# Will this change to a Trainium2 kernel pass its check?

The kernel runs 3 model parts in a row (swinl, vae, smol135) on the 8 cores of one Trainium2 chip. It is written with Tile and Bass and kept as a source tree under src/, which a build step joins into one file. The check builds it, runs it in the instruction-level simulator with the race detector on, and compares the outputs with a reference. The source before the change passes.

## The change

~~~diff
--- a/src/swinl/attn.py
+++ b/src/swinl/attn.py
@@ -41,6 +41,8 @@
     jobs = [(2 * t + j, k, 256 * k + 128 * t) for k in range(3) for t in range(2)]
     jobs += [(4, k, 768 + 128 * (k % 2)) for k in ((0, 1), (2,))[j]]
     for tile, k, col in jobs:
+        if j and p == 5 and col >= 512:
+            ps, col = m.bank[7][:].bitcast(BF16), col - 512
         i = P.transpose(out=ps[:, col : col + 128], in_=s.p[:, UNITS * (p % 3) + tile, 128 * k : 128 * k + 128], identity=m.c.eye)
     i.then_inc(l.pe, 1)
 def evacuate(m, l, p, at, j, dve=False):
@@ -49,12 +51,8 @@
     if p >= 4:
         q.wait_ge(l.pe, at.pe + PE[f"O{(p - 4) // 2}"])
     q.wait_ge(l.pe, at.pe + PE[f"{'TU'[j]}{p}"])
-    cols = slice(0, (1024, 896)[j])
-    if j and p == 5:
-        if not act:
-            q.wait_ge(l.act, at.act + ACT["F5"])
-        cols = slice(0, 448) if act else slice(448, 896)
-    out, ps = s.pt[:, p % 4, j, cols], m.bank[4 + j][:].bitcast(BF16)[:, cols]
+    n, first = ((1024, 896)[j], 0) if j == 0 or p < 5 else ((512, 0) if act else (384, 512))
+    out, ps = s.pt[:, p % 4, j, first : first + n], m.bank[7 if dve else 4 + j][:].bitcast(BF16)[:, 0:n]
     if act:
         q.activation(out=out, in_=ps, func=COPY).then_inc(l.act, 1)
     else:
~~~

## Review

The diff moves three or so transposes of pair 5, half 1 into bank 7 and drops a wait on F5 in evacuate. In the file of both hunks, what else names bank 7?

~~~text
$ cat -n src/swinl/attn.py | sed -n '1,80p'
1	from src.common.api import ALU, BF16, COPY, EXP, LN, X, ds
2	from src.common.stream import landed
3	from src.swinl import plan
4	from src.swinl.config import ACT, DVE, ON_ACT, PE, UNITS
5	def unit(m, u):
6	    return m.bank[u % 4][:, 0:320]
7	def scores(m, l, u, at):
8	    s, P, p, j = m.s, m.nc.tensor, u // UNITS, u % UNITS
9	    g, t = p // 2, j // 2
10	    if j == 0:
11	        P.wait_ge(l.pool, at.pool + p + 1)
12	        P.wait_ge(l.act, at.act + ACT[f"k{g}"])
13	        if p % 2 == 0:
14	            landed(P, m.rings[0], *plan.BIAS[g])
15	    if u >= 4:
16	        P.wait_ge(l.act, at.act + ACT[f"X{u - 4}"])
17	    ps = unit(m, u)
18	    parts = ((ps, 2 * p + j % 2),) if t < 2 else ((ps[0:64], 2 * p), (ps[64:128], 2 * p + 1))
19	    for out, h in parts:
20	        n = 128 if t < 2 else 64
21	        P.matmul(out, lhsT=m.c.flip[:, 0:n], rhs=s.bias[g][:, h % 4, 256 - 128 * t : 576 - 128 * t], start=True, stop=False)
22	        i = P.matmul(out, lhsT=s.qz[:, g, h % 4, 128 * t : 128 * t + n], rhs=s.kt[:, g, :], start=False, stop=True)
23	    i.then_inc(l.pe, 1)
24	def maximum(m, l, u, at):
25	    s, V = m.s, m.nc.vector
26	    V.wait_ge(l.pe, at.pe + PE[f"S{u}"])
27	    V.tensor_reduce(out=s.mx[:, u : u + 1], in_=unit(m, u), axis=X, op=ALU.max, negate=True).then_inc(l.dve, 1)
28	def exp(m, l, u, at):
29	    s, S, p = m.s, m.nc.scalar, u // UNITS
30	    if p >= 3 and u % UNITS == 0:
31	        S.wait_ge(l.pe, at.pe + max(PE[f"T{p - 3}"], PE[f"U{p - 3}"]))
32	    S.wait_ge(l.dve, at.dve + DVE[f"M{u}"])
33	    S.activation(out=s.p[:, u % 15, 0:320], in_=unit(m, u), func=EXP, bias=s.mx[:, u : u + 1]).then_inc(l.act, 1)
34	def flip(m, l, p, at, j):
35	    s, P = m.s, m.nc.tensor
36	    P.wait_ge(l.act, at.act + ACT[f"X{UNITS * p + 4}"])
37	    before = f"{'EF'[j]}{p - 1}"
38	    if p:
39	        P.wait_ge(*((l.act, at.act + ACT[before]) if before in ACT else (l.dve, at.dve + DVE[before])))
40	    ps = m.bank[4 + j][:].bitcast(BF16)
41	    jobs = [(2 * t + j, k, 256 * k + 128 * t) for k in range(3) for t in range(2)]
42	    jobs += [(4, k, 768 + 128 * (k % 2)) for k in ((0, 1), (2,))[j]]
43	    for tile, k, col in jobs:
44	        i = P.transpose(out=ps[:, col : col + 128], in_=s.p[:, UNITS * (p % 3) + tile, 128 * k : 128 * k + 128], identity=m.c.eye)
45	    i.then_inc(l.pe, 1)
46	def evacuate(m, l, p, at, j, dve=False):
47	    s, act = m.s, j == 1 and p in ON_ACT and not dve
48	    q = m.nc.scalar if act else m.nc.vector
49	    if p >= 4:
50	        q.wait_ge(l.pe, at.pe + PE[f"O{(p - 4) // 2}"])
51	    q.wait_ge(l.pe, at.pe + PE[f"{'TU'[j]}{p}"])
52	    cols = slice(0, (1024, 896)[j])
53	    if j and p == 5:
54	        if not act:
55	            q.wait_ge(l.act, at.act + ACT["F5"])
56	        cols = slice(0, 448) if act else slice(448, 896)
57	    out, ps = s.pt[:, p % 4, j, cols], m.bank[4 + j][:].bitcast(BF16)[:, cols]
58	    if act:
59	        q.activation(out=out, in_=ps, func=COPY).then_inc(l.act, 1)
60	    else:
61	        q.tensor_copy(out, ps).then_inc(l.dve, 1)
62	def mix(m, l, g, at):
63	    s, P = m.s, m.nc.tensor
64	    for name in (f"E{2 * g}", f"E{2 * g + 1}", f"F{2 * g}", f"{'G' if g == 2 else 'F'}{2 * g + 1}", *(("v0", "v1", "v2") if g == 0 else (f"N{g - 1}",))):
65	        P.wait_ge(*((l.act, at.act + ACT[name]) if name in ACT else (l.dve, at.dve + DVE[name])))
66	    for k in range(3):
67	        for i in range(4):
68	            pt, j, h = s.pt[:, (2 * g + i // 2) % 4], i % 2, 4 * g + i
69	            c = 768 + 128 * (k % 2) + 64 * j
70	            for bank, lhs in ((6, s.v[:, k, 32 * h : 32 * h + 32]), (7, m.c.ones[:, 0:32])):
71	                out = m.bank[bank][32 * i : 32 * i + 32, :]
72	                P.matmul(out[:, 0:256], lhsT=lhs, rhs=pt[:, j, 256 * k : 256 * k + 256], start=k == 0, stop=k == 2, skip_group_check=True)
73	                last = P.matmul(out[:, 256:320], lhsT=lhs, rhs=pt[:, k // 2, c : c + 64], start=False, stop=k == 2, skip_group_check=True)
74	    last.then_inc(l.pe, 1)
75	def log(m, l, g, at):
76	    m.nc.scalar.wait_ge(l.pe, at.pe + PE[f"O{g}"])
77	    m.nc.scalar.activation(out=m.s.ln[:], in_=m.bank[7][:, 0:320], func=LN).then_inc(l.act, 1)
78	def reciprocal(m, l, g, at):
79	    s, S = m.s, m.nc.scalar
80	    S.wait_ge(l.act, at.act + ACT[f"L{g}"])
~~~

Lines 34-61 and 64 show pair 5, half 1 split between F5 and G5, and line 64 waits on G5 in place of F5 for g=2. Hazards: mix(2) may read pt before F5 finishes; bank 7 may be overwritten before log(1) reads it at line 77; mix(2) may write bank 7 too early. ACT, DVE, PE and ON_ACT come from config (line 4). In what order are F5, L1, N1, G5 counted?

~~~text
$ cat -n src/swinl/config.py | sed -n '1,60p'
1	D, WINDOW, OWN, HEADS, HEAD = 768, 320, 160, 12, 32
2	FEATS = 6
3	TILES = ((0, 128), (1, 128), (2, 64))
4	HIDDEN = 24
5	SCALE, EPS = 0.176776695, 1e-5
6	PAIRS, UNITS = 6, 5
7	PE_ORDER = (
8	    "Q0 K0 Q1 K1 S0 S1 S2 S3 S4 S5 S6 S7 T0 U0 S8 S9 Q2 S10 S11 S12 V1 U1 S13 T1 S14 S15 S16 K2 S17 U2 V0 T2 S18 V2 S19 S20 O0 "
9	    "T3 S21 U3 S22 S23 S24 O1 S25 S26 S27 S28 S29 T4 U4 T5 U5 O2"
10	).split()
11	DVE_ORDER = (
12	    "q0 q1 M0 M1 M2 M3 M4 M5 M6 M7 E0 F0 M8 M9 q2 M10 M11 M12 v1 F1 E1 M13 M14 M15 M16 M17 F2 v0 E2 M18 v2 M19 M20 E3 N0 C0 "
13	    "M21 M22 M23 M24 M25 M26 N1 C1 M27 M28 M29 E4 E5 G5 N2 C2"
14	).split()
15	ACT_ORDER = (
16	    "k0 k1 X0 X1 X2 X3 X4 X5 X6 X7 X8 X9 X10 X11 X12 X13 X14 k2 X15 X16 X17 X18 X19 X20 L0 R0 F3 X21 X22 X23 L1 R1 X24 X25 X26 "
17	    "X27 X28 X29 F4 F5 L2 R2"
18	).split()
19	PE, DVE, ACT = ({name: n + 1 for n, name in enumerate(order)} for order in (PE_ORDER, DVE_ORDER, ACT_ORDER))
20	ON_ACT = (3, 4, 5)
21	PROJECT_BANK = {"Q0": 7, "K0": 6, "Q1": 7, "K1": 6, "Q2": 7, "V1": 6, "K2": 7, "V0": 6, "V2": 7}
22	BANK_BEFORE = {"Q1": "q0", "K1": "k0", "Q2": "q1", "V1": "k1", "K2": "q2", "V0": "v1", "V2": "k2"}
~~~

The read of attn.py lines 1-80 showed that evacuate picks its engine by j, p, ON_ACT and dve, but showed no caller. Who calls evacuate, flip, mix, log and reciprocal, and where else is bank 7 named in src/?

~~~text
$ grep -rnE 'evacuate|flip\(|mix\(|log\(|reciprocal\(|bank\[|\bbank\b|dve=True' src
src/swinl/ln2.py:6:    ps = lambda k, c: m.bank[2 * k + c][:80, 0:384]
src/swinl/ln2.py:15:        V.reciprocal(rs, s.rs2[:80, k : k + 1]).then_inc(l.dve, 1)
src/swinl/ln2.py:22:    spot = lambda f: m.bank[4 + f // 3][:].bitcast(BF16)[:, 160 * (f % 3) : 160 * (f % 3) + 160]
src/swinl/mlp.py:11:        ps, cols = m.bank[2 * k + c][:80, 0:384], slice(384 * c, 384 * c + 384)
src/swinl/mlp.py:22:        out = m.bank[6 + f // 3][:, 160 * (f % 3) : 160 * (f % 3) + 160]
src/swinl/mlp.py:30:            out = m.bank[6 + f // 3][:, 160 * (f % 3) + 80 * k : 160 * (f % 3) + 80 * k + 80]
src/swinl/mlp.py:45:        ps = m.bank[UP[u % 4]][:, 0:160]
src/swinl/front.py:7:    two = {"T": (attn.flip, 0), "U": (attn.flip, 1), "E": (attn.evacuate, 0), "F": (attn.evacuate, 1), "G": (attn.evacuate, 1, True)}
src/swinl/front.py:17:            (qkv.project if kind in "KQV" else qkv.evacuate)(m, l, name, at)
src/swinl/front.py:49:        done[l.act, act] = whole([c.vec[0], c.eps, s.mv, s.rs, s.ht, s.kt, s.p, s.mx, s.pt, s.ln, s.rec, *m.bank])
src/swinl/front.py:50:        done[l.pe, pe] = whole([c.tab16, c.ones, s.h, s.ht, s.wq, s.wk, s.wv, *s.bias, s.qz, s.kt, s.v, s.p, s.pt, s.xo, s.bo, c.rows[0], *m.bank])
src/swinl/front.py:51:        done[l.dve, dve] = done.get((l.dve, dve), []) + whole([c.tab16, c.tab32, c.ones, c.ones32, c.eps, c.vec[0], s.bo, c.rows1, s.x, s.h, s.st, s.mv, s.rs, s.ht, s.qt, s.v, s.bv, s.mx, s.pt, s.rec, s.mixo, *m.bank])
src/swinl/attn.py:6:    return m.bank[u % 4][:, 0:320]
src/swinl/attn.py:34:def flip(m, l, p, at, j):
src/swinl/attn.py:40:    ps = m.bank[4 + j][:].bitcast(BF16)
src/swinl/attn.py:46:def evacuate(m, l, p, at, j, dve=False):
src/swinl/attn.py:57:    out, ps = s.pt[:, p % 4, j, cols], m.bank[4 + j][:].bitcast(BF16)[:, cols]
src/swinl/attn.py:62:def mix(m, l, g, at):
src/swinl/attn.py:70:            for bank, lhs in ((6, s.v[:, k, 32 * h : 32 * h + 32]), (7, m.c.ones[:, 0:32])):
src/swinl/attn.py:71:                out = m.bank[bank][32 * i : 32 * i + 32, :]
src/swinl/attn.py:75:def log(m, l, g, at):
src/swinl/attn.py:77:    m.nc.scalar.activation(out=m.s.ln[:], in_=m.bank[7][:, 0:320], func=LN).then_inc(l.act, 1)
src/swinl/attn.py:78:def reciprocal(m, l, g, at):
src/swinl/attn.py:88:    V.tensor_tensor(out=s.mix[g][:], in0=v(m.bank[6][:, 0:320]), in1=v(s.rec[:, g % 2, :]), op=ALU.mult).then_inc(l.dve, 1)
src/swinl/back.py:11:        consts.evacuate(m, l, 1, 7)
src/swinl/back.py:23:        done[l.act, 34] = whole([m.c.vec[1], m.c.eps, s.mv2, s.h2, s.rs2, s.nb2, s.h2t, s.hid, s.xr, *m.bank])
src/swinl/back.py:24:        done[l.dve, 26] = whole([m.c.vec[1], s.st2, s.mv2, s.rs2, s.nb2, s.h2, s.h2t, s.x1, s.xl, s.st1, *m.bank])
src/swinl/back.py:25:        done[l.pe, 33] = whole([m.c.rows[1], m.c.tab16, s.mixo, *s.mixr, s.wo, s.h2, s.h2t, *s.wup, *s.wdn, s.hid, s.x1, *m.bank])
src/swinl/back.py:28:    with m.tc.tile_critical(name="swinl_rows", done={(l.pe, 2): whole([s.xl, s.xr, m.c.tab16, *m.bank[:2]]), (l.dve, 1): whole([s.yo, m.bank[0]]), (l.act, 1): whole([s.yo, m.bank[1]])}):
src/swinl/qkv.py:14:    bank = m.bank[PROJECT_BANK[name]]
src/swinl/qkv.py:20:            i = P.matmul(bank[:p, 0:384], lhsT=s.ht[:, f, 128 * t : 128 * t + p], rhs=s.wv[:, f, :], start=f == 0, stop=f == FEATS - 1)
src/swinl/qkv.py:23:            i = P.matmul(bank[:, 0:320], lhsT=w[:, f, 128 * n : 128 * n + 128], rhs=s.ht[:, f, :], start=f == 0, stop=f == FEATS - 1)
src/swinl/qkv.py:25:def evacuate(m, l, name, at):
src/swinl/qkv.py:27:    bank = m.bank[PROJECT_BANK[name.upper()]]
src/swinl/qkv.py:33:        q.activation(out=s.kt[:, n, :], in_=bank[:, 0:320], func=IDENT, bias=column(m, "swinl_b_k", n)).then_inc(l.act, 1)
src/swinl/qkv.py:35:        q.tensor_scalar(out=s.qt[:, n, :], in0=bank[:, 0:320], scalar1=column(m, "swinl_b_q", n), scalar2=SCALE, op0=ALU.add, op1=ALU.mult).then_inc(l.dve, 1)
src/swinl/qkv.py:38:        q.tensor_tensor(out=s.v[:p, n, :], in0=bank[:p, 0:384], in1=s.bv[:p, :], op=ALU.add).then_inc(l.dve, 1)
src/swinl/out.py:6:        ps, out = m.bank[6 + f // 3][:, 160 * (f % 3) : 160 * (f % 3) + 160], s.xl[:, :, f] if f < 4 else s.xr[:, :, f - 4]
src/swinl/out.py:25:        ps = m.bank[k][:, 0:384].bitcast(BF16)
src/swinl/out.py:31:    V.tensor_copy(s.yo[:80, 0, :], m.bank[0][:80, 0:384].bitcast(BF16)).then_inc(l.dve, 1)
(148 lines in all)
~~~

config.py lines 7-18 place L1 before F4 in ACT_ORDER, which bears on bank 7, and list F5 on ACT and G5 on DVE. front.py line 7, printed by the grep, maps F and G to evacuate. Does the dispatcher put any extra wait on PE before O2 that would cover F5, and does it issue in list order?

~~~text
$ cat -n src/swinl/front.py | sed -n '1,60p'
1	from src.common import consts, stream
2	from src.common.order import Lanes, whole
3	from src.swinl import attn, ln1, oproj, plan, qkv
4	from src.swinl.config import ACT, ACT_ORDER, DVE, DVE_ORDER, PAIRS, PE, PE_ORDER
5	def steps(m, l, at, second):
6	    one = {"S": attn.scores, "M": attn.maximum, "X": attn.exp, "O": attn.mix, "L": attn.log, "R": attn.reciprocal, "N": attn.divide, "C": attn.own_half}
7	    two = {"T": (attn.flip, 0), "U": (attn.flip, 1), "E": (attn.evacuate, 0), "F": (attn.evacuate, 1), "G": (attn.evacuate, 1, True)}
8	    for name in (*PE_ORDER, *DVE_ORDER, *ACT_ORDER):
9	        kind, n = name[0], int(name[1:])
10	        if name == "O2":
11	            oproj.start(m, l, at.act + ACT["X29"], second)
12	        if kind in one:
13	            one[kind](m, l, n, at)
14	        elif kind in two:
15	            two[kind][0](m, l, n, at, *two[kind][1:])
16	        else:
17	            (qkv.project if kind in "KQV" else qkv.evacuate)(m, l, name, at)
18	    for p in range(PAIRS):
19	        qkv.spread(m, l, p, at)
20	def run(m):
21	    nc, c, s, l = m.nc, m.c, m.s, m.lanes[0]
22	    done = {}
23	    with m.tc.tile_critical(name="swinl_front", done=done):
24	        first = plan.front(m)
25	        stream.send(m, m.rings[0], first)
26	        m.pid_dve = nc.vector.snap(nc.vector.partition_id())
27	        m.half_dve = nc.vector.snap(m.pid_dve % 2)
28	        pid = nc.sync.snap(nc.sync.partition_id())
29	        second = plan.back(m, pid)
30	        late = consts.late(m)
31	        nc.sync.wait_ge(l.dve, 3)
32	        stream.send(m, m.rings[0], second, len(first), late, m.latesem)
33	        consts.load(m, l)
34	        ln1.run(m, l, pe=0, act=0, dve=3)
35	        nc.scalar.preload_act_table_set("natural_log_exp_and_others")
36	        at = Lanes(pe=7, act=6, dve=20, pool=2)
37	        stream.landed(nc.vector, m.rings[0], plan.TABLES)
38	        nc.vector.tensor_copy(c.tab16[:, 128:256], c.tab32[:, 128:256]).then_inc(l.dve, 1)
39	        at = at._replace(dve=at.dve + 1)
40	        steps(m, l, at, len(first))
41	        nc.scalar.preload_act_table_set("sqrt_and_others")
42	        pe, act, dve, pool = at.pe + len(PE), at.act + len(ACT), at.dve + len(DVE), at.pool + PAIRS
43	        done |= stream.finished(m.rings[0], first + second)
44	        for g in range(3):
45	            done[l.dve, at.dve + DVE[f"N{g}"]] = [s.mix[g][:]]
46	        done[m.vecsem, 16 * len(consts.EARLY)] = [c.rows[0][:]]
47	        done[m.latesem, 16 * len(late)] = [c.rows[1][:]]
48	        done[l.pool, pool] = whole([s.qz, s.qt, s.p])
49	        done[l.act, act] = whole([c.vec[0], c.eps, s.mv, s.rs, s.ht, s.kt, s.p, s.mx, s.pt, s.ln, s.rec, *m.bank])
50	        done[l.pe, pe] = whole([c.tab16, c.ones, s.h, s.ht, s.wq, s.wk, s.wv, *s.bias, s.qz, s.kt, s.v, s.p, s.pt, s.xo, s.bo, c.rows[0], *m.bank])
51	        done[l.dve, dve] = done.get((l.dve, dve), []) + whole([c.tab16, c.tab32, c.ones, c.ones32, c.eps, c.vec[0], s.bo, c.rows1, s.x, s.h, s.st, s.mv, s.rs, s.ht, s.qt, s.v, s.bv, s.mx, s.pt, s.rec, s.mixo, *m.bank])
~~~

The listing of attn.py showed bank 7 written by mix at lines 72-73 and read by log on ACT at line 77; the grep added a DVE read of bank 6 at line 88. Does anything in reciprocal or the normalising step touch bank 7 or order ACT against PE?

~~~text
$ cat -n src/swinl/attn.py | sed -n '75,110p'
75	def log(m, l, g, at):
76	    m.nc.scalar.wait_ge(l.pe, at.pe + PE[f"O{g}"])
77	    m.nc.scalar.activation(out=m.s.ln[:], in_=m.bank[7][:, 0:320], func=LN).then_inc(l.act, 1)
78	def reciprocal(m, l, g, at):
79	    s, S = m.s, m.nc.scalar
80	    S.wait_ge(l.act, at.act + ACT[f"L{g}"])
81	    if g == 2:
82	        S.wait_ge(l.dve, at.dve + DVE["N0"])
83	    S.activation(out=s.rec[:, g % 2, :], in_=s.ln[:], func=EXP, scale=-1.0).then_inc(l.act, 1)
84	def divide(m, l, g, at):
85	    s, V = m.s, m.nc.vector
86	    V.wait_ge(l.act, at.act + ACT[f"R{g}"])
87	    v = lambda t: t.rearrange("p (h t) -> p h t", h=2)
88	    V.tensor_tensor(out=s.mix[g][:], in0=v(m.bank[6][:, 0:320]), in1=v(s.rec[:, g % 2, :]), op=ALU.mult).then_inc(l.dve, 1)
89	def own_half(m, l, g, at):
90	    s, V = m.s, m.nc.vector
91	    V.wait_ge(l.dve, at.dve + DVE[f"N{g}"])
92	    V.tensor_copy(s.mixo[:, g, :], s.mix[g][:, ds(m.half_dve, 1), :].rearrange("p h t -> p (h t)")).then_inc(l.dve, 1)
~~~

The grep printed s.pt at attn.py line 57 and in front.py line 49, and the listing showed it at attn.py line 68 too. Where is pt allocated and with what shape, so that the slices [0:512] and [512:896] of half 1 can be set against the columns that mix reads?

~~~text
$ grep -rnE '\bpt\b|def wait_ge|G5|F5' src/swinl
src/swinl/config.py:13:    "M21 M22 M23 M24 M25 M26 N1 C1 M27 M28 M29 E4 E5 G5 N2 C2"
src/swinl/config.py:17:    "X27 X28 X29 F4 F5 L2 R2"
src/swinl/front.py:49:        done[l.act, act] = whole([c.vec[0], c.eps, s.mv, s.rs, s.ht, s.kt, s.p, s.mx, s.pt, s.ln, s.rec, *m.bank])
src/swinl/front.py:50:        done[l.pe, pe] = whole([c.tab16, c.ones, s.h, s.ht, s.wq, s.wk, s.wv, *s.bias, s.qz, s.kt, s.v, s.p, s.pt, s.xo, s.bo, c.rows[0], *m.bank])
src/swinl/front.py:51:        done[l.dve, dve] = done.get((l.dve, dve), []) + whole([c.tab16, c.tab32, c.ones, c.ones32, c.eps, c.vec[0], s.bo, c.rows1, s.x, s.h, s.st, s.mv, s.rs, s.ht, s.qt, s.v, s.bv, s.mx, s.pt, s.rec, s.mixo, *m.bank])
src/swinl/attn.py:55:            q.wait_ge(l.act, at.act + ACT["F5"])
src/swinl/attn.py:57:    out, ps = s.pt[:, p % 4, j, cols], m.bank[4 + j][:].bitcast(BF16)[:, cols]
src/swinl/attn.py:68:            pt, j, h = s.pt[:, (2 * g + i // 2) % 4], i % 2, 4 * g + i
src/swinl/attn.py:72:                P.matmul(out[:, 0:256], lhsT=lhs, rhs=pt[:, j, 256 * k : 256 * k + 256], start=k == 0, stop=k == 2, skip_group_check=True)
src/swinl/attn.py:73:                last = P.matmul(out[:, 256:320], lhsT=lhs, rhs=pt[:, k // 2, c : c + 64], start=False, stop=k == 2, skip_group_check=True)
~~~

front.py lines 8-17 issue PE names in order and place oproj.start before O2; attn.py lines 75-92 add no PE wait; the grep gave line 55 as the explicit F5 wait by name and no allocation of pt. Does oproj.start, given the X29 count, wait on ACT far enough to cover F5, and which banks does it write?

~~~text
$ cat -n src/swinl/oproj.py | sed -n '1,50p'
1	from src.common.stream import landed
2	from src.swinl import plan
3	def spots(m):
4	    return [(k, c, m.bank[2 * k + c][:80, 0:384], slice(384 * c, 384 * c + 384)) for k in range(2) for c in range(2)]
5	def start(m, l, act, second):
6	    s, P = m.s, m.nc.tensor
7	    P.wait_ge(l.act, act)
8	    landed(P, m.rings[0], *(second + k for k in plan.RESIDUAL))
9	    for k, c, ps, cols in spots(m):
10	        P.matmul(ps, lhsT=m.c.eye[:80, :80], rhs=s.xo[:80, k, cols], start=True, stop=False)
11	        P.matmul(ps, lhsT=m.c.ones[:, 0:80], rhs=s.bo[:, cols], start=False, stop=False)
12	def run(m, l, pe):
13	    s, P = m.s, m.nc.tensor
14	    for g in range(3):
15	        for k, c, ps, cols in spots(m):
16	            P.matmul(ps, lhsT=s.mixo[:, g, 80 * k : 80 * k + 80], rhs=s.wo[:, g, cols], start=False, stop=False)
17	    for k, c, ps, cols in spots(m):
18	        for g in range(3):
19	            i = P.matmul(ps, lhsT=s.mixr[g][:, 80 * k : 80 * k + 80], rhs=s.wo[:, 3 + g, cols], start=False, stop=g == 2)
20	        i.then_inc(l.pe, 1)
~~~

The grep for pt matched no allocation in src/swinl, so its layout stays open. Which lines anywhere in src/ declare a tile called pt or the list bank, and with what shape?

~~~text
$ grep -rnE '"pt"|pt=|pt:|swinl_pt|bank =|bank=|psum' src
src/swinl/qkv.py:14:    bank = m.bank[PROJECT_BANK[name]]
src/swinl/qkv.py:27:    bank = m.bank[PROJECT_BANK[name.upper()]]
src/common/arena.py:65:    m.bank = [nc.alloc_psum_tensor(f"bank{b}", [128, 512], F32) for b in range(8)]
src/smol135/attn.py:39:        if bank == 4:
~~~

config.py lines 12-18 count F5 on ACT and G5 on DVE, and the mix wait list takes G5 for g=2. How does the simulator's race detector order accesses of two engines: by semaphore waits alone, or by time as well?

~~~text
$ grep -rnE 'race detector|data race|happens.before|race' docs
(library or docs, not printed)
~~~

oproj.py line 7 waits for the passed count X29, which config.py line 17 puts ahead of F5, so it does not cover F5; lines 4-11 write banks 0 to 3. The grep over src showed arena.py line 65 allocating bank but no pt, and the docs matches printed no race rule. Where in the libraries is a race found?

~~~text
$ grep -rnE '[Rr]ace.?[Dd]etect|RaceCondition|vector clock|happens.before' lib/concourse
(library or docs, not printed)
~~~

The grep pointed to race_detector.pyi: RaceCondition and its subclasses are at lines 41-54 and the class RaceDetector begins at line 112. In that stub, does PsumBankConflict bear on DVE at bank 7 with ACT at bank 5?

~~~text
$ cat -n lib/concourse/race_detector.pyi | sed -n '36,95p'
(library or docs, not printed)
~~~

attn.py lines 57 and 68-73 slice pt as (p % 4, half, columns), but no declaration of pt has been printed. Which lines of src/ allocate these tiles, so that the columns F5 writes can be told from those G5 writes?

~~~text
$ grep -rnE '1024|pt |alloc_sbuf|\(4, 2' src
src/swinl/attn.py:52:    cols = slice(0, (1024, 896)[j])
src/common/arena.py:3:SBUF_BYTES = 207 * 1024
src/common/arena.py:14:    ("s_pt", B, 4, 2, 1024), ("s_ln", F, 320), ("s_rec", F, 2, 320), ("s_st", F, 3, 2, 6), ("s_mv", F, 3, 2), ("s_rs", F, 6),
src/common/arena.py:56:            t = nc.alloc_sbuf_tensor_at(e[0], [128, *e[2:]], e[1], offset=base + at)
src/common/consts.py:19:    m.edges = nc.inline_tensor(edge.reshape(1024, 2), name="edges")
src/smol135/mlp.py:44:        for n, half in enumerate((4, 2, 1)):
~~~

The stub race_detector.pyi, lines 44-46, describes one case of PsumBankConflict: two engines touch the same bank of PSUM, inside a single quadrant of 32 partitions, and nothing orders them; F5 in bank 5 and G5 in bank 7 are not in the same bank. arena.py line 14 gives s_pt four slots of two halves of 1024. F5 now writes slot 1, half 1, columns 0:512, which mix(2) reads at k=0 and k=1 while it waits for G5 and not for F5. Does the check report this pair?

## Verdict

1. The change puts columns 512:896 of U5 into bank 7, lets G5 (DVE) copy them, and drops G5's wait for F5 (ACT), which copies columns 0:512 of bank 5.
2. Before: attn.py line 64 makes O2 wait for E4, E5, F4, G5 and N1, not F5. G5 waited for F5 at line 55, so G5 carried F5's completion to PE.
3. Now G5 follows U5 without F5. F4 has a lower ACT count than F5 (config.py line 17), E4, E5 and N1 precede G5 on DVE, and oproj.start (front.py line 11) waits for X29, also before F5. U5 itself waits for F4.
4. Main risk: F5 writes pt slot 5 % 4 = 1, half 1, columns 0:512. Mix(2) with i=3 reads slot (4 + 1) % 4 = 1, half 1, columns 0:256 and 256:512 (lines 68-72). Nothing orders these accesses: the hazard fires as a data race.
5. Bank 7, overwritten by U5: log(1) reads it at line 77. L1 precedes F4 on ACT and U5 waits for F4 (line 39). Closed.
6. Bank 7, overwritten by O2: line 64 waits for G5. Closed.
7. Columns: the jobs with col 512, 640 and 768 land at 0, 128 and 256, matching the 384 that G5 copies. Closed.
8. No cycle: G5 lost a wait, and the PE order is unchanged. How the detector derives order was not read; a report of this pair is likely.

Forecast: data race.

## The check

~~~text
tile_stack_swinl_vae_smol135.py: 32 modules, 1459 lines
E   concourse.bass_interp.WorkerRaceCondition: Worker process crashed during simulation: 1 (exit code 1), 2 (exit code 1), 3 (exit code 1), 4 (exit code 1), 5 (exit code 1), 6 (exit code 1), 7 (exit code 1), 8 (exit code 1)
E   Worker 1 raised bass_rust.RaceCondition: Single-core race (core 0)
E   READ(timed_kernel/s_pt_124) without proper synchronization with prior op WRITE(timed_kernel/s_pt_124) which is Activation instruction #50, but this READ is only synchronized with Activation instructions through #49.
E   Prior Instruction I-1095 : ACT Activation wait:S[a_pe]>=60 out=[dt.bfloat16@timed_kernel/s_pt_124_set+3072:[[8192, 128], [1, 512]]] in=[dt.bfloat16@bank5_set:[[1024, 128], [1, 512]], 0, 1, 0] func=ActivationFunctionType.Copy  update:S[a_act]++1 layer=timed_kernel
E   Current Instruction I-867 :  PE Matmult out=[dt.float32@bank6_set+49152:[[512, 32], [1, 256]]] in=[dt.bfloat16@timed_kernel/s_pt_124_set+3072:[[8192, 128], [1, 256]], dt.bfloat16@timed_kernel/s_v_121_set+352:[[1152, 128], [1, 32]]] start_tensor_calc=True stop_tensor_calc=False tile_size=(128, 32) tile_position=(0, 96)  layer=timed_kernel
E   Prior WRITE AP: PhysicalAccessPattern(ap=[[8192, 128], [1, 512]], offset=3072, dtype=dt.bfloat16, dynamic_ap_info=None, memref='timed_kernel/s_pt_124', memsetref='timed_kernel/s_pt_124_set', shape_register=None, bass_ap=None)
E   Current READ AP: PhysicalAccessPattern(ap=[[8192, 128], [1, 256]], offset=3072, dtype=dt.bfloat16, dynamic_ap_info=None, memref='timed_kernel/s_pt_124', memsetref='timed_kernel/s_pt_124_set', shape_register=None, bass_ap=None)
E   Shadow view of prior WRITE:583
E   Shadow view of current READ:447
E   Prior Instruction Traceback:
E     File "test_sim_stack_swinl_vae_smol135.py", line 1161, in test_tile_stack_swinl_vae_smol135
E       _rtest()
E     File "test_sim_stack_swinl_vae_smol135.py", line 867, in test_tile_stack_swinl_vae_smol135
E       _ret = tile_stack_swinl_vae_smol135_kernel(tc, ins, outs)
E     File "src/main.py:22, in tile_stack_swinl_vae_smol135_kernel
E       schedule__run(tc, ins, outs)
E     File "src/schedule.py:27, in schedule__run
E       schedule__layers(m)
E     File "src/schedule.py:30, in schedule__layers
E       swinl_front__run(m)
E     File "src/swinl/front.py:40, in swinl_front__run
E       swinl_front__steps(m, l, at, len(first))
E     File "src/swinl/front.py:15, in swinl_front__steps
E       two[kind][0](m, l, n, at, *two[kind][1:])
E     File "src/swinl/attn.py:57, in swinl_attn__evacuate
E       q.activation(out=out, in_=ps, func=common_api__COPY).then_inc(l.act, 1)
E   Current Instruction Traceback:
E     File "test_sim_stack_swinl_vae_smol135.py", line 1161, in test_tile_stack_swinl_vae_smol135
E       _rtest()
E     File "test_sim_stack_swinl_vae_smol135.py", line 867, in test_tile_stack_swinl_vae_smol135
E       _ret = tile_stack_swinl_vae_smol135_kernel(tc, ins, outs)
E     File "src/main.py:22, in tile_stack_swinl_vae_smol135_kernel
E       schedule__run(tc, ins, outs)
E     File "src/schedule.py:27, in schedule__run
E       schedule__layers(m)
E     File "src/schedule.py:30, in schedule__layers
E       swinl_front__run(m)
E     File "src/swinl/front.py:40, in swinl_front__run
E       swinl_front__steps(m, l, at, len(first))
E     File "src/swinl/front.py:13, in swinl_front__steps
...
E     File "src/swinl/attn.py:70, in swinl_attn__mix
E       P.matmul(out[:, 0:256], lhsT=lhs, rhs=pt[:, j, 256 * k : 256 * k + 256], start=k == 0, stop=k == 2, skip_group_check=True)
E   caused by RuntimeError: in instruction I-867: OpDebugInfo(OpDebugInfoData { op_name: None, tensorizer_id: None, filename: Some("tile_stack_swinl_vae_smol135.py"), lineno: Some(915), bass_funcname: Some("swinl_attn__mix"), kernel_name: Some("test_tile_stack_swinl_vae_smol135:timed_kernel"), 
E   (The other workers' errors are in this exception's `raised`, and on stderr.)
1 failed
~~~

## Finding the cause

The check reports the expected pair: a PE read of s_pt at 3072 with only 49 of the needed 50 ACT instructions covered, after an ACT write there. 3072 is slot 1 times 2048 plus half 1 times 1024. Line 64 of the original source is the wait list of mix. Does the kernel pass when mix(2) waits for F5 as well as G5?

The message names an ACT write of s_pt at offset 3072, 512 columns wide, from bank5 (F5, evacuate) and a PE matmul of mix that reads 256 columns there into bank6; PE is synchronized with ACT only through instruction 49, and the write is number 50. The wait list of mix (attn.py line 64 before the change) names G5 in place of F5 for g=2. That was enough while G5 on DVE itself waited for F5, since G5's increment then stood for both parts of half 1. The change deleted this wait in evacuate when it gave G5 its own bank 7. G5 can now finish before F5, and F4, the last ACT count PE has met, lies one place ahead of F5 in ACT_ORDER. The matmul with i=3 therefore reads slot 1, half 1 unordered.

~~~diff
--- a/src/swinl/attn.py
+++ b/src/swinl/attn.py
@@ -59,7 +59,7 @@
         q.tensor_copy(out, ps).then_inc(l.dve, 1)
 def mix(m, l, g, at):
     s, P = m.s, m.nc.tensor
-    for name in (f"E{2 * g}", f"E{2 * g + 1}", f"F{2 * g}", f"{'G' if g == 2 else 'F'}{2 * g + 1}", *(("v0", "v1", "v2") if g == 0 else (f"N{g - 1}",))):
+    for name in (f"E{2 * g}", f"E{2 * g + 1}", f"F{2 * g}", f"F{2 * g + 1}", *(("G5",) if g == 2 else ()), *(("v0", "v1", "v2") if g == 0 else (f"N{g - 1}",))):
         P.wait_ge(*((l.act, at.act + ACT[name]) if name in ACT else (l.dve, at.dve + DVE[name])))
     for k in range(3):
         for i in range(4):
~~~

The kernel likely passes. Before O2, PE waits for F5 on ACT and G5 on DVE, which cover both parts of slot 1, half 1. F5 needs U5 and O0, both ahead of O2 on PE, so no cycle arises, and the two copies still run side by side from banks 5 and 7.

~~~text
tile_stack_swinl_vae_smol135.py: 32 modules, 1459 lines
Relative error of output 0 in the simulator: 3.998e-03
Relative error of output 1 in the simulator: 4.599e-03
Relative error of output 2 in the simulator: 5.428e-03
1 passed
~~~

## Why

In src/swinl/attn.py, mix(2) waits for G5 on DVE but not for F5 on ACT. Before the change, G5 itself waited for F5, so its increment covered both copies into slot 1, half 1 of s_pt. The change moved G5's columns to bank 7 and deleted that wait, leaving F5's write of columns 0:512 unordered against the matmul reads. The check raised RaceCondition on this pair: a PE read at offset 3072, synchronized with ACT only through instruction 49, against ACT write 50. With F5 named beside G5 in the wait list of mix(2), the kernel passed.

In these runs, mix(2) held when its waits covered F5, through G5's own wait or by naming F5 beside G5, and failed when neither did.

Read before the verdict: src/swinl/attn.py:1-80, src/swinl/config.py:1-60, src/swinl/front.py:1-60, src/swinl/attn.py:75-110, src/swinl/oproj.py:1-50, lib/concourse/race_detector.pyi:36-95.
